# Will this change to a Trainium2 kernel pass its check?

The kernel runs 3 model parts in a row (retnet, hunyuan, clip) on the 8 cores of one Trainium2 chip. It is written with Tile and Bass and kept as a source tree under src/, which a build step joins into one file. The check builds it, runs it in the instruction-level simulator with the race detector on, and compares the outputs with a reference. The source before the change passes.

## The change

~~~diff
--- a/src/clip/start.py
+++ b/src/clip/start.py
@@ -69,7 +69,7 @@
 def first_norm(L, ch):
     for m in range(MT):
         last = {"sets": ("normed", ch.name)} if m == MT - 1 else {}
-        on_act = m % 3 == 1 if ch is CHUNKS[0] else m % 3 != 0
+        on_act = m % 3 != 0
         evacuate = ("act", 0.4) if on_act else ("dve", 0.25)
         yield Cost(("pe", 0.15), evacuate, bank="mm", needs=[("rows", ch.tiles[-1])], rank=4, **last)
         if m == 0:
--- a/src/common/memory.py
+++ b/src/common/memory.py
@@ -42,7 +42,7 @@
 88672   8288   hunyuan.qkv           retnet.more       hunyuan.attention
 97280   15936  hunyuan.scores        hunyuan.attention hunyuan.attention
 88992   17856  hunyuan.cross         hunyuan.query     hunyuan.cross
-88992   5632   hunyuan.down          hunyuan.up        hunyuan.down
+88992   1408   hunyuan.down          hunyuan.up        hunyuan.down
 208736  2112   hunyuan.o             hunyuan.down      hunyuan.down
 96160   2112   hunyuan.xb            hunyuan.up        hunyuan.up
 106848  4608   hunyuan.up            hunyuan.up        hunyuan.up
@@ -134,7 +134,8 @@
 hunyuan.bup    7
 hunyuan.up     0 1 2 3 4 5
 hunyuan.x2     6 7
-hunyuan.down   0 1 2 3 4 5
+hunyuan.down   0 1 2 3 4
+hunyuan.finish 5
 hunyuan.warm   6 7 2 4
 
 clip.mm        0 1 2
--- a/src/hunyuan/ffn.py
+++ b/src/hunyuan/ffn.py
@@ -71,12 +71,9 @@
     L.down_block.send(L.recv[tt][:], part[:], f"recv{tt}", rearrange="R p (S n) -> S p R n", sizes={"n": SL})
 @scoped
 def down_finish(L, tt):
-    add = L.nc.vector.tensor_tensor
-    r, o, t4 = L.recv[tt], L.o.next(), L.t4.next()
-    add(t4[:], r[:, 0:4, :], r[:, 4:8, :], ALU.add)
-    add(t4[:, 0:2, :], t4[:, 0:2, :], t4[:, 2:4, :], ALU.add)
-    add(t4[:, 0, :], t4[:, 0, :], t4[:, 1, :], ALU.add)
-    add(t4[:, 1, :], t4[:, 0, :], L.gsl[:], ALU.mult)
-    add(o[:], t4[:, 1, :], L.x2tok[:, tt, :], ALU.add)
+    r, o, gated = L.recv[tt], L.o.next(), L.gated.next()
+    total = summed(L, "finish", [P, SL], [(L.ident[:], r[:, c, :]) for c in range(8)])
+    L.nc.vector.tensor_tensor(gated[:], total[:], L.gsl[:], ALU.mult)
+    L.nc.vector.tensor_tensor(o[:], gated[:], L.x2tok[:, tt, :], ALU.add)
     L.handover.send(tt, o[:], f"rows{tt}")
 
--- a/src/hunyuan/layer.py
+++ b/src/hunyuan/layer.py
@@ -133,10 +133,10 @@
 def down(L):
     for tt in range(NT + 2):
         if tt >= 2:
-            yield Cost(("dve", 2.5), needs=[("recv", tt - 2)], sets=("landed", tt - 2), lag=5.0, rank=0)
+            yield Cost(("pe", 0.75), ("dve", 0.8), needs=[("recv", tt - 2)], sets=("landed", tt - 2), lag=5.0, rank=0)
             down_finish(L, tt - 2)
         if tt < NT:
-            yield Cost(("pe", 4.3), ("act", 0.6), sets=("recv", tt), lag=4.0 + tt, rank=0)
+            yield Cost(("pe", 4.3), ("act", 0.6), sets=("recv", tt), lag=4.5, rank=0)
             down_matmul(L, tt)
     yield Cost(("pool", 0.1), join=True)
     L.handover.all_sent()
--- a/src/hunyuan/plan.py
+++ b/src/hunyuan/plan.py
@@ -75,5 +75,5 @@
     ring = L.mem.ring
     L.hid = L.take("hid", "hid", [P, HT, NT, P], BF)
     L.part, L.u3 = ring("part", "part", [P, D], BF, 3), ring("up", "u3", [P, 8, HALF], F32, 3)
-    L.t4, L.o = ring("down", "t4", [P, 4, SL], F32, 2), ring("o", "o", [P, SL], BF, NT)
+    L.gated, L.o = ring("down", "gated", [P, SL], F32, 2), ring("o", "o", [P, SL], BF, NT)
 
~~~

## Review

The diff shrinks hunyuan.down from 5632 to 1408 bytes, moves bank 5 to hunyuan.finish, and rewrites down_finish with summed. Starting from the memory.py hunks: which regions and banks lie beside these, and how are lifetimes written in the table?

~~~text
$ cat -n src/common/memory.py | sed -n '20,99p'
20	111936  7264   retnet.turned         retnet.start      retnet.down
21	119200  11328  retnet.early          retnet.start      retnet.ffn
22	130528  16384  retnet.w_o            retnet.start      retnet.ffn
23	146912  16384  retnet.w_up           retnet.start      retnet.more
24	163296  24576  retnet.landing        retnet.start      retnet.attention
25	187872  24576  retnet.landing_late   retnet.start      retnet.ffn
26	
27	107264  3264   own_rows              retnet.down       hunyuan.qkv
28	186176  26112  handover.first        retnet.down       hunyuan.qkv
29	113632  16896  handover.second       hunyuan.down      clip.start
30	
31	256     33728  hunyuan.heads         hunyuan.qkv       hunyuan.cross
32	33984   384    hunyuan.rstd          hunyuan.cross     hunyuan.up
33	34560   13824  hunyuan.text          hunyuan.qkv       hunyuan.attention
34	34560   11072  hunyuan.own           hunyuan.query     hunyuan.up
35	45632   2112   hunyuan.x2tok         hunyuan.query     hunyuan.down
36	48384   30976  hunyuan.w_o           hunyuan.qkv       hunyuan.query
37	48384   16896  hunyuan.w_up          hunyuan.cross     hunyuan.up
38	65280   8448   hunyuan.part          hunyuan.up        hunyuan.down
39	79360   8448   hunyuan.residual      hunyuan.query     hunyuan.up
40	71424   1120   hunyuan.bias_rows     retnet.down       retnet.last
41	79360   7040   hunyuan.z             retnet.last       hunyuan.qkv
42	88672   8288   hunyuan.qkv           retnet.more       hunyuan.attention
43	97280   15936  hunyuan.scores        hunyuan.attention hunyuan.attention
44	88992   17856  hunyuan.cross         hunyuan.query     hunyuan.cross
45	88992   5632   hunyuan.down          hunyuan.up        hunyuan.down
46	208736  2112   hunyuan.o             hunyuan.down      hunyuan.down
47	96160   2112   hunyuan.xb            hunyuan.up        hunyuan.up
48	106848  4608   hunyuan.up            hunyuan.up        hunyuan.up
49	113632  5632   hunyuan.w_mod2        retnet.more       hunyuan.qkv
50	119264  11264  hunyuan.norm          retnet.down       hunyuan.qkv
51	113632  16896  hunyuan.gathered      hunyuan.query     hunyuan.up
52	130528  12672  hunyuan.keep          retnet.down       hunyuan.down
53	143200  16896  hunyuan.hT            retnet.last       hunyuan.qkv
54	163296  11616  hunyuan.w_qkv         retnet.ffn        hunyuan.qkv
55	143200  30976  hunyuan.w_co          hunyuan.attention hunyuan.cross
56	174880  2112   hunyuan.mixT          hunyuan.query     hunyuan.query
57	143200  16896  hunyuan.recv          hunyuan.down      hunyuan.down
58	174912  11264  hunyuan.w_mod01       retnet.ffn        retnet.last
59	176992  30976  hunyuan.w_cq          hunyuan.attention hunyuan.query
60	176992  16896  hunyuan.w_mod345      hunyuan.cross     hunyuan.cross
61	193888  5632   hunyuan.gate          hunyuan.cross     hunyuan.up
62	208736  2112   hunyuan.x1b           hunyuan.query     hunyuan.query
63	176992  16896  hunyuan.w_down        hunyuan.up        hunyuan.down
64	199520  9216   hunyuan.hid           hunyuan.up        hunyuan.down
65	
66	256     20480  clip.w_qkv            hunyuan.up        clip.layers
67	20736   2560   clip.masks            hunyuan.up        clip.layers
68	23296   2048   clip.small            hunyuan.up        clip.layers
69	25344   6400   clip.part             hunyuan.down      clip.layers
70	31744   2240   clip.first            hunyuan.up        clip.start
71	33984   10240  clip.normed           hunyuan.down      clip.start
72	33984   14208  clip.mlp              clip.layers       clip.layers
73	48384   25600  clip.w_up             clip.start        clip.layers
74	73984   12800  clip.h                hunyuan.down      clip.layers
75	86784   1920   clip.recv_c           hunyuan.down      clip.layers
76	88704   6400   clip.norm             clip.start        clip.layers
77	95328   2560   clip.voth             hunyuan.down      clip.layers
78	98272   7680   clip.w_o              hunyuan.up        clip.layers
79	105952  7680   clip.recv             hunyuan.down      clip.layers
80	113632  25600  clip.w_down           clip.layers       clip.layers
81	139232  19456  clip.softmax          clip.start        clip.layers
82	160096  15360  clip.yall             hunyuan.up        clip.layers
83	176992  7040   clip.heads            clip.start        clip.layers
84	184032  3200   clip.x                clip.start        clip.layers
85	187232  6400   clip.hid              clip.start        clip.layers
86	193888  5120   clip.koth             hunyuan.down      clip.layers
87	199520  7680   clip.y                clip.start        clip.layers
88	207200  4480   clip.norm2            clip.start        clip.layers
89	"""
90	BANKS = """
91	retnet.v       0 7 6 0 0 0
92	retnet.g       5 4 3 2 2 6
93	retnet.qk      2 1 2 6 1 3
94	retnet.st      2 7 1 7 5 7 2 4
95	retnet.mix     0 4 5 3 4 1
96	retnet.mixT    5 3 4 6 6 0
97	retnet.o       1 7 5 7 6 7
98	retnet.x1      5 3 2 3 2 7
99	retnet.u       4 5
~~~

Lines 45, 76 and 66 to 88 show hunyuan.down at 88992 until stage hunyuan.down, with clip.norm at 88704 from clip.start; the bank table begins at line 90. Reading on: which pools hold banks 5 and 0 to 4 around hunyuan.finish, and how are they placed?

~~~text
$ cat -n src/common/memory.py | sed -n '100,179p'
100	retnet.hidT    1 6 6 6 6 6
101	retnet.d       0 1 2 3
102	retnet.sum     7
103	
104	hunyuan.cond   7
105	hunyuan.mod    7 7 3
106	hunyuan.bqkv   6
107	hunyuan.heads  7
108	hunyuan.vec    6
109	hunyuan.turn   0 1 2
110	hunyuan.qk     3 4
111	hunyuan.v      5 6
112	hunyuan.turnqk 7
113	hunyuan.max    0 1 2 3 4 5 0 1 2 0 1 5
114	hunyuan.half   0 1
115	hunyuan.exp    2 4
116	hunyuan.row    7
117	hunyuan.pv     6
118	hunyuan.text   0 1
119	hunyuan.kv     4 5
120	hunyuan.textk  6
121	hunyuan.xown   1 2
122	hunyuan.mix    3
123	hunyuan.o      0 1 2
124	hunyuan.cq     0 1
125	hunyuan.cqn    2
126	hunyuan.cs     3 4 7 3 0 1 4 7
127	hunyuan.cturn  5
128	hunyuan.cpv    6
129	hunyuan.mix2   2
130	hunyuan.co     0 1 7
131	hunyuan.mean   3
132	hunyuan.var    4
133	hunyuan.gate   5 6 5
134	hunyuan.bup    7
135	hunyuan.up     0 1 2 3 4 5
136	hunyuan.x2     6 7
137	hunyuan.down   0 1 2 3 4 5
138	hunyuan.warm   6 7 2 4
139	
140	clip.mm        0 1 2
141	clip.s         3 4
142	clip.t         6 7
143	"""
144	AREAS = {name: (int(lo), int(size), STAGES.index(a), STAGES.index(b))
145	         for lo, size, name, a, b in (line.split() for line in PLAN.splitlines() if line)}
146	TURNS = {kind: [int(b) for b in banks] for kind, *banks in (line.split() for line in BANKS.splitlines() if line)}
147	def check():
148	    for name, (lo, size, a, b) in AREAS.items():
149	        assert 0 <= lo and lo + size <= END and lo % 32 == 0 and a <= b, name
150	        for other, (lo2, size2, a2, b2) in AREAS.items():
151	            apart = lo + size <= lo2 or lo2 + size2 <= lo or b < a2 or b2 < a
152	            assert other == name or apart, (name, other)
153	    assert all(0 <= b < 8 for banks in TURNS.values() for b in banks)
~~~

Line 137 shows hunyuan.down on banks 0 to 5 before the change, of which the diff takes away 5; in lines 140 to 142 clip.mm holds 0 1 2, clip.s 3 4 and clip.t 6 7. From the names in the diff: where are summed, bank turns, down_finish, recv, t4, gsl and ident defined and used in src?

~~~text
$ grep -rnE 'def summed|summed\(|TURNS|down_finish|down_matmul|\.t4\b|gsl|ident\b.*=|def ring|recv\[|L\.recv =|L\.recv\b' src
src/retnet/layer.py:23:    "x": lambda L, b: L.stream.hold([L.x1r[b]]), "p": lambda L, b: L.stream.hold([L.recv[b]]),
src/retnet/layer.py:46:    names = [f"x1_{b}" for b in later] + [f"part{b}" for b in L.recv]
src/retnet/layer.py:47:    L.ffn_block = open_block(L, [*(L.x1r[b] for b in later), *L.recv.values()], names)
src/retnet/project.py:16:    L.v_ps[b] = summed(L, "v", [P, DV], _contraction(L, b, L.wv))
src/retnet/project.py:18:    L.g_ps[b] = summed(L, "g", [P, DV], _contraction(L, b, L.wg))
src/retnet/plan.py:73:        L.recv[b] = L.take("ffn", f"recv{b}", [P, CORES, CW], BF)
src/retnet/ffn.py:10:    L.o_ps[b] = summed(L, "o", [P, CW], [(L.mr[b][:, h, j, :], L.wo[:, h, j, :]) for h in range(H) for j in range(NE)])
src/retnet/ffn.py:33:    L.u_ps[b] = summed(L, "u", [P, DV], [
src/retnet/ffn.py:44:        ps = summed(L, "d", [P, 512], [(L.hidT[b][:, j, :], L.wdn[j][:, n:n + 512]) for j in range(NE)])
src/retnet/ffn.py:46:    L.ffn_block.send(L.recv[b][:], part[:], f"part{b}", rearrange="R p (S n) -> S p R n", sizes={"n": CW})
src/retnet/ffn.py:48:    add, recv = L.nc.vector.tensor_tensor, L.recv[b]
src/retnet/ffn.py:50:        total = summed(L, "sum", [P, CW], [(L.ident[:], recv[:, c, :]) for c in range(CORES)])[:]
src/retnet/ffn.py:53:        add(out=t[:], in0=recv[:, 0:4, :], in1=recv[:, 4:8, :], op=ALU.add)
src/retnet/retention.py:20:    L.mix_ps[b] = summed(L, "mix", [P, DV], [(L.pT[b][:, d, :], L.V[b - d][:]) for d in range(b + 1)])
src/hunyuan/layer.py:13:    down_finish, down_matmul, gate_rows, own_gate, prepare_up, residual_rows, split_gate, up_first, up_second,
src/hunyuan/layer.py:128:    L.recv = [L.take("recv", "recv", [P, 8, SL], BF) for _ in range(NT)]
src/hunyuan/layer.py:132:    L.down_block = L.handover.open([f"{n}{tt}" for n in ("recv", "rows") for tt in range(NT)], also=L.recv)
src/hunyuan/layer.py:137:            down_finish(L, tt - 2)
src/hunyuan/layer.py:140:            down_matmul(L, tt)
src/hunyuan/text.py:20:    kv = summed(L, "kv", [P, 2, SL], [(L.memT[:, kt, 128 * i:128 * i + 128], L.wckv[:, :, kt, :]) for kt in range(8)])
src/hunyuan/plan.py:78:    L.t4, L.o = ring("down", "t4", [P, 4, SL], F32, 2), ring("o", "o", [P, SL], BF, NT)
src/hunyuan/ffn.py:32:    L.gsl = L.keep("gsl", [P, SL])
src/hunyuan/ffn.py:33:    L.nc.scalar.copy(L.gsl[:], L.gate[:, bass.ds(L.m.index(L.nc.scalar) * SL, SL)])
src/hunyuan/ffn.py:63:    _up_finish(L, summed(L, "up", [P, 8, HALF], [_up_term(L, 1, ht, kt) for kt in range(KT)]), 1, ht)
src/hunyuan/ffn.py:65:def down_matmul(L, tt):
src/hunyuan/ffn.py:71:    L.down_block.send(L.recv[tt][:], part[:], f"recv{tt}", rearrange="R p (S n) -> S p R n", sizes={"n": SL})
src/hunyuan/ffn.py:73:def down_finish(L, tt):
src/hunyuan/ffn.py:75:    r, o, t4 = L.recv[tt], L.o.next(), L.t4.next()
src/hunyuan/ffn.py:79:    add(t4[:, 1, :], t4[:, 0, :], L.gsl[:], ALU.mult)
src/common/products.py:7:def summed(L, kind, shape, terms):
src/common/arena.py:1:from src.common.memory import AREAS, END, TURNS, check
src/common/arena.py:14:        self.serial, self.turns = 0, dict.fromkeys(TURNS, 0)
src/common/arena.py:24:        bank, name = TURNS[kind][turn % len(TURNS[kind])], kind.replace(".", "_")
src/common/arena.py:36:    def ring(self, name, shape, dtype, n):
src/common/arena.py:58:    def ring(self, area, name, shape, dtype, n):
src/common/machine.py:11:        self.ident = identity(self, self.arena.area("ident"))
src/common/machine.py:20:        self.ident, self.stream = m.ident, m.stream
src/common/memory.py:146:TURNS = {kind: [int(b) for b in banks] for kind, *banks in (line.split() for line in BANKS.splitlines() if line)}
src/common/memory.py:153:    assert all(0 <= b < 8 for banks in TURNS.values() for b in banks)
src/common/tiles.py:13:    nc, ident = m.nc, area.take("ident", [P, P], BF)
(50 lines in all)
~~~

The grep showed that L.ident is a BF tile (tiles.py line 13) and that turns and rings live in src/common/arena.py, where line 24 picks the bank by turn. How does arena.py give out a bank, a ring slot and the bytes, and what waits guard reuse?

~~~text
$ cat -n src/common/arena.py | sed -n '1,75p'
1	from src.common.memory import AREAS, END, TURNS, check
2	from src.common.names import BF, F32, U16
3	BANK = 2048
4	def width(shape, dtype):
5	    size = 2 if dtype in (BF, U16) else 4
6	    for n in shape[1:]:
7	        size *= n
8	    return -(-size // 32) * 32
9	class Arena:
10	    def __init__(self, tc, stack):
11	        check()
12	        self.sbuf = stack.enter_context(tc.sbuf_pool(name="arena", bufs=1))
13	        self.psum = stack.enter_context(tc.psum_pool(name="banks", bufs=1))
14	        self.serial, self.turns = 0, dict.fromkeys(TURNS, 0)
15	    def area(self, name):
16	        return Area(self, name, *AREAS[name][:2])
17	    def place(self, name, shape, dtype, offset):
18	        self.serial += 1
19	        assert offset + width(shape, dtype) <= END, name
20	        return self.sbuf.tile(shape, dtype, name=f"{name}_{self.serial}", offset=offset)
21	    def bank(self, kind, shape, dtype):
22	        self.serial += 1
23	        turn, self.turns[kind] = self.turns[kind], self.turns[kind] + 1
24	        bank, name = TURNS[kind][turn % len(TURNS[kind])], kind.replace(".", "_")
25	        return self.psum.tile(shape, dtype, name=f"{name}_{self.serial}", offset=BANK * bank)
26	class Area:
27	    def __init__(self, arena, name, start, size):
28	        self.arena, self.name, self.start, self.size = arena, name, start, size
29	        self.taken = 0
30	    def at(self, name, shape, dtype, offset=0):
31	        assert offset + width(shape, dtype) <= self.size, (self.name, name, offset, self.size)
32	        return self.arena.place(name, shape, dtype, self.start + offset)
33	    def take(self, name, shape, dtype):
34	        offset, self.taken = self.taken, self.taken + width(shape, dtype)
35	        return self.at(name, shape, dtype, offset)
36	    def ring(self, name, shape, dtype, n):
37	        offset, size = self.taken, width(shape, dtype)
38	        self.taken += n * size
39	        return Ring(self, name, [offset + k * size for k in range(n)], shape, dtype)
40	class Ring:
41	    def __init__(self, area, name, places, shape, dtype):
42	        self.area, self.name, self.places, self.shape, self.dtype, self.turn = area, name, places, shape, dtype, 0
43	    def next(self, shape=None):
44	        place, self.turn = self.places[self.turn % len(self.places)], self.turn + 1
45	        return self.area.at(self.name, shape or self.shape, self.dtype, place)
46	class Tenant:
47	    def __init__(self, arena, layer):
48	        self.arena, self.layer, self.areas = arena, layer, {}
49	    def area(self, name):
50	        full = name if name in AREAS else f"{self.layer}.{name}"
51	        if full not in self.areas:
52	            self.areas[full] = self.arena.area(full)
53	        return self.areas[full]
54	    def take(self, area, name, shape, dtype=F32):
55	        return self.area(area).take(name, shape, dtype)
56	    def at(self, area, name, shape, dtype=F32, offset=0):
57	        return self.area(area).at(name, shape, dtype, offset)
58	    def ring(self, area, name, shape, dtype, n):
59	        return self.area(area).ring(name, shape, dtype, n)
60	    def bank(self, kind, shape, dtype=F32):
61	        return self.arena.bank(f"{self.layer}.{kind}", shape, dtype)
~~~

The first grep placed summed at line 7 of src/common/products.py, and the new down_finish depends on it. What tile shape, bank and matmul order does summed give for kind finish?

~~~text
$ cat -n src/common/products.py | sed -n '1,30p'
1	def product(m, out, terms, opens=True, closes=True, shared=False):
2	    terms = list(terms)
3	    for i, (lhs, rhs) in enumerate(terms):
4	        one = m.nc.tensor.matmul(
5	            out, lhs, rhs, start=opens and i == 0, stop=closes and i == len(terms) - 1, skip_group_check=shared)
6	    return one
7	def summed(L, kind, shape, terms):
8	    ps = L.bank(kind, shape)
9	    product(L, ps[:], terms)
10	    return ps
11	def products(m, sums):
12	    for out, lhs, rhs, first, last in sums:
13	        m.nc.tensor.matmul(out, lhs, rhs, start=first, stop=last, skip_group_check=True)
14	def turn(m, pairs):
15	    for dst, src in pairs:
16	        n = src.shape[0]
17	        one = m.nc.tensor.transpose(dst, src, m.ident[0:n, 0:n])
18	    return one
19	def turn_strided(L, ps, src, n, out=None):
20	    turn(L, [(ps[:, j, :], src[:, j::n]) for j in range(n)])
21	    if out is not None:
22	        L.nc.vector.tensor_copy(out=out[:], in_=ps[:])
23	def turn_blocks(L, ps, src, blocks):
24	    turn(L, [(ps[:, i, :], src[:, 128 * m:128 * m + 128]) for i, m in enumerate(blocks)])
25	def keep_warm(m, ps, const, n):
26	    for _ in range(n):
27	        m.nc.tensor.matmul(ps[:], const[:, 0:128], const[:, 0:ps.shape[1]], start=True, stop=True)
~~~

arena.py lines 21 to 25 place a PSUM tile at the bank of its kind's turn, without a private guard; products.py lines 1 to 10 issue one matmul per term into it, eight for the terms in the diff. From the layer.py hunk: what surrounds down, and what is emitted beside it?

~~~text
$ cat -n src/hunyuan/layer.py | sed -n '96,146p'
96	    L.gate = L.stream.gate("heads_arrived")
97	    L.wcq, plan_cq = plan_square(L, "w_cq")
98	    L.wco, plan_co = plan_square(L, "w_co")
99	    L.stream.prefetch("cross", [plan_cq, L.gate, plan_co[:4], plan_co[4:]])
100	    L.nc.scalar.preload_act_table_set("natural_log_exp_and_others")
101	def output(L):
102	    residual_tiles(L)
103	    run(L, ORDER_OUTPUT, STEPS)
104	def cross(L):
105	    own_tiles(L)
106	    L.cross_block = open_block(L, [L.m345, *L.cAll, L.rall, L.x2tok], "first0 first1 second rstd x2tok mod345")
107	    L.x2T = L.xpT
108	    cross_tiles(L)
109	    run(L, ORDER_CROSS, STEPS)
110	def second_norm(L):
111	    block = L.cross_block
112	    centre(L)
113	    for g in (0, 4, 8):
114	        gate_rows(L, g)
115	    for i, (k0, k1) in enumerate(((0, 3), (3, KT))):
116	        block.share(L.cAll[0][:, :, k0:k1, :], L.cT[:, 0, k0:k1, :], f"first{i}")
117	    deviation(L)
118	    block.share(L.rall[:], L.rstd[:], "rstd")
119	    block.share(L.cAll[1][:], L.cT[:, 1, :, :], "second")
120	    L.stream.later("w_down", plan_down(L), L.rall)
121	    L.nc.scalar.preload_act_table(ACTF.Gelu_apprx_tanh)
122	    ffn_tiles(L)
123	    finish_mod(L, L.m345[:, :, 0:2 * KT], 1, 3)
124	    prepare_up(L)
125	    own_gate(L)
126	def up(L):
127	    up_first(L, lambda: residual_rows(L))
128	    L.recv = [L.take("recv", "recv", [P, 8, SL], BF) for _ in range(NT)]
129	    for ht in range(HT):
130	        up_second(L, ht)
131	    L.handover = Handover(L, "handover.second", NT, SL)
132	    L.down_block = L.handover.open([f"{n}{tt}" for n in ("recv", "rows") for tt in range(NT)], also=L.recv)
133	def down(L):
134	    for tt in range(NT + 2):
135	        if tt >= 2:
136	            yield Cost(("dve", 2.5), needs=[("recv", tt - 2)], sets=("landed", tt - 2), lag=5.0, rank=0)
137	            down_finish(L, tt - 2)
138	        if tt < NT:
139	            yield Cost(("pe", 4.3), ("act", 0.6), sets=("recv", tt), lag=4.0 + tt, rank=0)
140	            down_matmul(L, tt)
141	    yield Cost(("pool", 0.1), join=True)
142	    L.handover.all_sent()
~~~

Lines 133 to 142 show down as a generator of Cost steps with needs, sets and lag, closing with a pool step marked join. From Cost in the diff: where is it consumed, and which clip generators are merged with down?

~~~text
$ grep -rnE 'Cost\(|class Cost|\.lag\b|\.rank\b|\.join\b|merge|interleave|down\(|first_norm|all_sent|class Handover|"landed"|"rows"|bank=' src
src/retnet/layer.py:59:    L.handover.all_sent()
src/hunyuan/layer.py:120:    L.stream.later("w_down", plan_down(L), L.rall)
src/hunyuan/layer.py:132:    L.down_block = L.handover.open([f"{n}{tt}" for n in ("recv", "rows") for tt in range(NT)], also=L.recv)
src/hunyuan/layer.py:133:def down(L):
src/hunyuan/layer.py:136:            yield Cost(("dve", 2.5), needs=[("recv", tt - 2)], sets=("landed", tt - 2), lag=5.0, rank=0)
src/hunyuan/layer.py:139:            yield Cost(("pe", 4.3), ("act", 0.6), sets=("recv", tt), lag=4.0 + tt, rank=0)
src/hunyuan/layer.py:141:    yield Cost(("pool", 0.1), join=True)
src/hunyuan/layer.py:142:    L.handover.all_sent()
src/hunyuan/loads.py:37:def plan_down(L):
src/hunyuan/qkv.py:12:    L.before.merge_moments(tt, st[:, 0:2], L.triples[:])
src/schedule.py:35:    clip.both_layers(C, hunyuan.down(H), H.handover)
src/common/handover.py:9:class Handover:
src/common/handover.py:26:    def merge_moments(self, b, mv, triples):
src/common/handover.py:34:    def all_sent(self):
src/common/handover.py:35:        self.block.all_sent("sent", len(self.sources), self.sources)
src/common/handover.py:48:            yield Cost(("dma", 0.1), needs=[("landed", b)])
src/common/order.py:18:        tag = fn.__name__ + "_".join(str(a) for a in args if isinstance(a, (int, str)))
src/common/exchange.py:29:    def all_sent(self, sent, n, sources):
src/common/arms.py:15:        self.rank, self.die = self.core % GROUP, self.core // GROUP
src/common/arms.py:51:            dsts = [me.dst(h[:, me.rank], me.peer(j)) for j in range(GROUP) if j != me.rank]
src/common/arms.py:52:            return dict(srcs=[h[:, me.rank]], dsts=dsts)
src/common/arms.py:56:            mates = [(me.rank + d) % GROUP for d in range(1, GROUP)]
src/common/arms.py:57:            return dict(pieces=[([src[:, j]], [me.dst(dst[:, (me.rank - j) % GROUP - 1], me.peer(j))]) for j in mates])
src/common/planner.py:2:class Cost:
src/common/planner.py:4:        self, *ops, join=False, side=False, bank=None, banks=1, hold=None, keep=False, free=False,
src/common/planner.py:7:        self.ops, self.join, self.side, self.hold = ops, join, side, hold
src/common/planner.py:9:        self.needs, self.sets, self.lag, self.rank = needs, sets, lag, rank
src/common/planner.py:37:        return self.ranks[at] if at < len(self.ranks) else self.cost.rank
src/common/planner.py:53:        at = max([s.done + HOP if c.join or c.side else s.ready, *(self.events[e] for e in c.needs)])
src/common/planner.py:61:            options = [(at, s.rank(self.block), s.place, s) for s in able if (at := self.start_of(s)) < NEVER]
src/common/planner.py:90:            self.events[c.sets] = t + c.lag
src/common/tiles.py:3:    names = " ".join("abcdef"[: len(ap.shape) - 1])
src/common/tiles.py:6:    names = " ".join("abcdef"[: len(ap.shape) - 2])
src/clip/norm.py:12:    yield Cost(("act", act(cols)), ("pe", 0.35), join=True, bank="t", keep=True, rank=1)
src/clip/norm.py:16:    yield Cost(("dve", dve(cols * 1.2)), ("act", act(cols)), join=True, free=True, hold=0, rank=1)
src/clip/norm.py:21:    yield Cost(("pe", 0.35), ("dve", 8 * dve(no, 0.14)), join=True, bank="t", rank=1)
src/clip/norm.py:27:    yield Cost(("pool", 0.1 + cols / 500), rank=1)
src/clip/norm.py:30:    yield Cost(("dve", 2 * dve(cols * 1.1)), join=True, rank=1)
src/clip/norm.py:36:    yield Cost(("pool", 0.1 + MT * ch.own / 500), join=True, rank=4, needs=[("cols", VECTORS[name][0])])
src/clip/norm.py:41:    yield Cost(("pe", mm(cols)), bank="t", keep=True, rank=1)
(85 lines in all)
~~~

schedule.py line 35 runs clip.both_layers with hunyuan.down(H) as its second argument; planner.py line 4 carries bank, banks and hold, and line 9 stores lag. Following the call to clip's layer file: how are the streams merged, and which bank budgets does clip set?

~~~text
$ cat -n src/clip/layer.py | sed -n '25,100p'
25	        yield send_cost(("v", l, name), ch, RINGS_KV)
26	        swap(L, ch, l, 1)
27	        yield from project_q(L, ch, l)
28	        yield from attend(L, ch, l)
29	        yield from project_out(L, ch, l)
30	        yield send_cost(("po", l, name), ch, RINGS)
31	        scatter_partials(L, ch, "a")
32	        yield from reduce_partials(L, ch, "a", ("po", l, name))
33	        yield from layer_norm(L, ch, l, 1)
34	        yield send_cost(("hm", l, name), ch, RINGS)
35	        all_gather(L, ch, "m")
36	        yield from add_bias(L, ch, l, "b_down")
37	        yield from ffn_up(L, ch, l, ("hm", l, name))
38	        yield from ffn_down(L, ch, l)
39	        yield send_cost(("pd", l, name), ch, RINGS)
40	        scatter_partials(L, ch, "m")
41	        yield from reduce_partials(L, ch, "m", ("pd", l, name))
42	        if l + 1 < LAYERS:
43	            yield from layer_norm(L, ch, l + 1, 0)
44	            yield send_cost(("ha", l + 1, name), ch, RINGS)
45	            all_gather(L, ch, "a")
46	            yield from add_bias(L, ch, l + 1, "b_o")
47	            yield Cost(("pool", 0.0), needs=[("ha", l + 1, name)])
48	    yield from finish(L, ch)
49	def prefetch(L):
50	    first_weights(L)
51	    loads = [mask_load(L), *first_gain_loads(L)]
52	    for table, queue in ((1, "small"), (0, "own"), (2, "own")):
53	        loads += vector_loads(L, table, queue)
54	    L.stream.load(loads)
55	def prepare(L):
56	    pe = L.nc.tensor
57	    L.rank_pe = pe.snap(L.m.index(pe) % GROUP)
58	    make_constants(L)
59	    stream_tiles(L)
60	    head_tiles(L)
61	    spread_first_gains(L)
62	def open_up(L):
63	    yield Cost(("pool", 0.1), needs=[("recv", 1)])
64	    open_exchanges(L)
65	    yield Cost(("pool", 1.0), needs=[("recv", 5)], sets="free")
66	    clear_heads(L)
67	def both_layers(L, before, handover):
68	    L.rows = handover.rows
69	    L.plan.events |= dict.fromkeys((("vec", 1), ("vec", 2), ("w_k", 0), ("w_v", 0), ("w_q", 0)), 0.0)
70	    first = [("before", before), ("stores", handover.stores()), ("rows", normalise_rows(L)), ("open", open_up(L))]
71	    chunks = [(ch.name, chunk_strand(L, ch)) for ch in CHUNKS]
72	    L.plan.run([*first, ("w", weight_strand(L)), *chunks, ("v", spread_vectors(L))])
73	    L.exchanges.settle()
~~~

Line 72 merges down with strands, and no bank budget is set there; open_up sets free after recv 5, an event whose lag the diff shortens. Which steps need free, who takes clip.norm, softmax and norm2 over hunyuan bytes, and what does kind down hold?

~~~text
$ grep -rnE '"free"|\("rows"|"norm2?"|"softmax"|"(down|clip\.mm|mm|hv|s)", \[|bank\("(down|mm|s|t)"|chunk_strand|def (tiles|open_exchanges|clear_heads|stream_tiles|head_tiles|norm_tiles|all_sent|stores|send|settle|opened?)\b|sets=\("rows|\.events\b|join_events' src
src/retnet/layer.py:58:def settle(L):
src/hunyuan/layer.py:71:    "turn": turn_tiles, "qkv": qkv_matmul, "norm": qkv_norm, "own": share_own_rows, "index": read_index,
src/hunyuan/plan.py:23:def head_tiles(L):
src/hunyuan/plan.py:39:def norm_tiles(L):
src/hunyuan/plan.py:40:    L.xh = L.mem.ring("norm", "xh", [P, D], BF, 4)
src/hunyuan/ffn.py:68:        d = L.bank("down", [P, 512])
src/common/handover.py:17:    def send(self, b, src, name):
src/common/handover.py:34:    def all_sent(self):
src/common/handover.py:46:    def stores(self):
src/common/exchange.py:24:    def send(self, dst, src, name, sent=None, alone=False, **how):
src/common/exchange.py:29:    def all_sent(self, sent, n, sources):
src/common/arms.py:30:    def settle(self, left=0):
src/common/arms.py:37:    def send(self, kind, build, mask, sources, landing, increments, receivers=range(CORES)):
src/common/planner.py:47:        self.events, self.marks, self.mark, self.now = {}, [(0.0, None)], None, 0.0
src/common/planner.py:53:        at = max([s.done + HOP if c.join or c.side else s.ready, *(self.events[e] for e in c.needs)])
src/common/planner.py:60:            able = [s for s in strands if s.cost is not None and all(e in self.events for e in s.cost.needs)]
src/common/planner.py:90:            self.events[c.sets] = t + c.lag
src/clip/norm.py:13:    xb, ps = L.scratch("ln_x", ch), L.bank("t", [P, no])
src/clip/norm.py:22:    ps = L.bank("t", [P, no])
src/clip/norm.py:43:    ps = L.bank("t", [P, MT, ch.own])
src/clip/config.py:39:    def tiles(self):
src/clip/output.py:8:    banks = [L.bank("t", [ch.own, 5 * P], BF) for _ in range(2)]
src/clip/layer.py:14:def chunk_strand(L, ch):
src/clip/layer.py:65:    yield Cost(("pool", 1.0), needs=[("recv", 5)], sets="free")
src/clip/layer.py:69:    L.plan.events |= dict.fromkeys((("vec", 1), ("vec", 2), ("w_k", 0), ("w_v", 0), ("w_q", 0)), 0.0)
src/clip/layer.py:70:    first = [("before", before), ("stores", handover.stores()), ("rows", normalise_rows(L)), ("open", open_up(L))]
src/clip/layer.py:71:    chunks = [(ch.name, chunk_strand(L, ch)) for ch in CHUNKS]
src/clip/start.py:51:    ps = L.bank("t", [P, MT, no])
src/clip/start.py:61:            yield Cost(("dve", 2.0), ("pool", 0.5), ("dve", 0.6), needs=[("landed", tt)], rank=4, sets=("rows", tt))
src/clip/start.py:74:        yield Cost(("pe", 0.15), evacuate, bank="mm", needs=[("rows", ch.tiles[-1])], rank=4, **last)
src/clip/start.py:78:        ps = L.bank("mm", [P, ch.n])
src/clip/project.py:25:    L.ps = summed(L, "mm", [rows, n], [(w[:, m, cols:cols + rows], h[:, :, m, :]) for m in range(MT)])
src/clip/project.py:30:        yield from project(L, ch, l, "w_k", i * P, needs=[("cols", 1), "free"])
src/clip/project.py:52:        ps = summed(L, "mm", [s.n, QKV], [(hv[:, m, s.q0:s.q0 + s.n], w[:, m, :]) for m in range(MT)])
src/clip/project.py:72:        ps = L.bank("mm", [P, count, n])
src/clip/exchanges.py:11:def open_exchanges(L):
src/clip/plan.py:10:    "smask": ("softmax", [P, 640], F32, 4), "rowmax": ("softmax", [P, 8], F32, 8),
src/clip/plan.py:17:        "normed": ("normed", [P, DIM], BF, 2), "probs": ("softmax", [P, keys], BF, live),
src/clip/plan.py:19:        "ln_c": ("norm", own, F32, 1), "ln_cg": ("norm", own, F32, 1),
src/clip/plan.py:20:        "ln_x": ("norm2", own, BF, 1), "ln_sq": ("norm2", own, BF, 1),
(51 lines in all)
~~~

project.py line 30 makes K wait for free; each tile of kind down that ffn.py line 68 takes is [P, 512], one bank. clip.s on bank 4 could spill into bank 5, which the diff gives to hunyuan.finish and no clip kind names. Who takes clip.s, how wide, and where do its keys come from?

~~~text
$ grep -rnE '\.bank\(|bank="s"|"s", |summed\(|keys\b|KEYS|MT\b.*=|DIM\b.*=|QKV\b.*=|CHUNKS *=|Chunk\(' src/clip
src/clip/norm.py:13:    xb, ps = L.scratch("ln_x", ch), L.bank("t", [P, no])
src/clip/norm.py:22:    ps = L.bank("t", [P, no])
src/clip/norm.py:25:    nc.vector.tensor_scalar(var, ps[:], 1.0 / DIM, EPS, op0=ALU.mult, op1=ALU.add)
src/clip/norm.py:31:    nc.vector.scalar_tensor_tensor(cg[:], along(rstd, 1, MT), SCALE, cg[:], op0=ALU.mult, op1=ALU.mult)
src/clip/norm.py:36:    yield Cost(("pool", 0.1 + MT * ch.own / 500), join=True, rank=4, needs=[("cols", VECTORS[name][0])])
src/clip/norm.py:43:    ps = L.bank("t", [P, MT, ch.own])
src/clip/config.py:4:DIM = 1280
src/clip/config.py:5:MT = DIM // P
src/clip/config.py:10:QKV = HEADS * HD
src/clip/config.py:41:CHUNKS = (
src/clip/config.py:42:    Chunk("a", 0, (Sub(128, 0, 0, 0),)),
src/clip/config.py:43:    Chunk("b", 1, (Sub(128, 256, 0, 0),)),
src/clip/config.py:44:    Chunk("c", 2, (Sub(64, 512, 0, 0),)),
src/clip/output.py:8:    banks = [L.bank("t", [ch.own, 5 * P], BF) for _ in range(2)]
src/clip/output.py:22:    yield Cost(("dve", dve(MT * ch.own)), join=True, rank=1)
src/clip/layer.py:69:    L.plan.events |= dict.fromkeys((("vec", 1), ("vec", 2), ("w_k", 0), ("w_v", 0), ("w_q", 0)), 0.0)
src/clip/start.py:48:        ("pe", 0.4 * len(ch.tiles)), ("act", act(MT * no)), bank="t", rank=6, needs=[("landed", ch.tiles[-1])],
src/clip/start.py:51:    ps = L.bank("t", [P, MT, no])
src/clip/start.py:78:        ps = L.bank("mm", [P, ch.n])
src/clip/project.py:10:    yield Cost(("pool", 0.1 + MT * ch.n / 1200), join=True, rank=2)
src/clip/project.py:23:    yield Cost(("pe", mm(n, MT)), ("act", act(n, 0.19)), bank="mm", needs=needs, rank=3, **more)
src/clip/project.py:25:    L.ps = summed(L, "mm", [rows, n], [(w[:, m, cols:cols + rows], h[:, :, m, :]) for m in range(MT)])
src/clip/project.py:48:        yield Cost(("pe", mm(QKV, MT)), ("act", act(QKV, 0.1)), bank="mm", needs=needs, rank=3)
src/clip/project.py:52:        ps = summed(L, "mm", [s.n, QKV], [(hv[:, m, s.q0:s.q0 + s.n], w[:, m, :]) for m in range(MT)])
src/clip/project.py:72:        ps = L.bank("mm", [P, count, n])
src/clip/exchanges.py:26:    keys = [(L.t[f"kown_{ch.name}"][:], L.t[f"koth{l}_{ch.name}"][:])]
src/clip/exchanges.py:27:    return keys, [v_tiles(L, ch, s, l)[:2] for s in ch.subs]
src/clip/exchanges.py:29:    keys, values = kv_moves(L, ch, l)
src/clip/exchanges.py:31:    return [b for _, b in keys], whole
src/clip/plan.py:15:    keys, live, turned = ((256, 4, 512), (512, 4, 1024), (640, 2, 640))[ch.index]
src/clip/plan.py:17:        "normed": ("normed", [P, DIM], BF, 2), "probs": ("softmax", [P, keys], BF, live),
src/clip/plan.py:29:        self.plan = Planner({kind: len(TURNS["clip." + kind]) for kind in ("mm", "s", "t")}, PRIORITY, BLOCK)
src/clip/attention.py:17:                    keys = slots_of(L.t[f"{side}_{c.name}"][lo:lo + HD, blk, :], r)
src/clip/attention.py:19:                    product(L, ps[i * s.n:(i + 1) * s.n, a:a + r.n], [(q[lo:lo + HD, blk, s.q0:s.q0 + s.n], keys)])
src/clip/attention.py:46:        ("act", len(groups) * act(width, 0.28)), bank="s", banks=len(groups) * per_group, hold=1,
src/clip/attention.py:52:        main = L.bank("s", [rows, min(width, 512)])
src/clip/attention.py:53:        banks.append((main, L.bank("s", [rows, width - 512]) if width > 512 else None))
src/clip/attention.py:86:    ps = L.bank("t", [P, tiles, cols], BF)
src/clip/attention.py:106:    out = summed(L, "mm", [rows, cols], terms)
src/clip/ffn.py:12:                ("pe", mm(n, MT)), bank=None if i else "mm", keep=not i, needs=[arrival, ("w_up", l)], rank=5
(44 lines in all)
~~~

attention.py lines 52 and 53 cap clip.s at 512 F32 columns, one bank, so bank 5 stays clear of it. start.py line 48 needs landed only, an event now earlier. Which tiles do these start steps write, and does first_norm hand its bank and engine back in order?

~~~text
$ cat -n src/clip/start.py | sed -n '34,92p'
34	    blocks = L.ident[:].rearrange("p (j g t) -> p g j t", g=DIES, t=BLK)
35	    picked = blocks[:, bass.ds(die, 1)].rearrange("p o j t -> p (o j) t")
36	    dve.tensor_copy(table[:, 1, :].rearrange("p (j t) -> p j t", t=BLK), picked)
37	    L.die_pick, flat = table[:, 1, :], table[:].rearrange("p a t -> p (a t)")
38	    L.own_pick = {}
39	    for n, i in ((P, 0), (P, 1), (HD, 0)):
40	        own = n // GROUP
41	        L.own_pick[n, i] = tile("small", f"own{n}_{i}", [P, own], BF)
42	        dve.tensor_copy(L.own_pick[n, i][:], flat[:, bass.ds(rank * own + HD * (1 - i), own)])
43	    dve.memset(L.t["mask_run"][:, 0:256], 0.0)
44	    L.rank_dve = rank
45	def first_residual(L, ch):
46	    no = ch.own
47	    yield Cost(
48	        ("pe", 0.4 * len(ch.tiles)), ("act", act(MT * no)), bank="t", rank=6, needs=[("landed", ch.tiles[-1])],
49	        sets=("residual", ch.name),
50	    )
51	    ps = L.bank("t", [P, MT, no])
52	    for m in range(MT):
53	        cols = slice(m * P, (m + 1) * P)
54	        product(L, ps[:, m, :], [(L.rows(tt, DIM)[:, cols], L.own_pick[ch.n, i][:]) for i, tt in enumerate(ch.tiles)])
55	    x = L.tile("x", f"x_{ch.name}", [P, MT, no], F32)
56	    L.nc.scalar.copy(x[:], ps[:])
57	def normalise_rows(L):
58	    nc, L.normed = L.nc, {}
59	    for ch in CHUNKS:
60	        for tt in ch.tiles:
61	            yield Cost(("dve", 2.0), ("pool", 0.5), ("dve", 0.6), needs=[("landed", tt)], rank=4, sets=("rows", tt))
62	            rows = L.rows(tt, DIM)
63	            stats, mv, var, rstd = (L.scratch(name)[:] for name in ("fn_stats", "fn_mv", "fn_var", "fn_rstd"))
64	            row_moments(L, stats, mv, rows, 4)
65	            nc.vector.tensor_scalar(var, mv[:, 1:2], EPS, None, op0=ALU.add)
66	            rsqrt_pool(L, rstd, var, L.neghalf[:])
67	            L.normed[tt] = L.scratch("normed", ch)
68	            normalised(L, L.normed[tt][:], rows, mv[:, 0:1], rstd)
69	def first_norm(L, ch):
70	    for m in range(MT):
71	        last = {"sets": ("normed", ch.name)} if m == MT - 1 else {}
72	        on_act = m % 3 == 1 if ch is CHUNKS[0] else m % 3 != 0
73	        evacuate = ("act", 0.4) if on_act else ("dve", 0.25)
74	        yield Cost(("pe", 0.15), evacuate, bank="mm", needs=[("rows", ch.tiles[-1])], rank=4, **last)
75	        if m == 0:
76	            h = L.chunk_tile("part", "h0", ch, [P, GROUP, MT, ch.own], BF)
77	            gain, bias = L.t["first_cols"][:, 0], L.t["first_cols"][:, 1]
78	        ps = L.bank("mm", [P, ch.n])
79	        for i, tt in enumerate(ch.tiles):
80	            product(L, ps[:, HD * i:HD * (i + 1)], [(L.normed[tt][:, m:m + MT * (P - 1) + 1:MT], L.die_pick)])
81	        src = ps[:].rearrange("p (r t) -> p r t", r=GROUP)
82	        one = affine(L, on_act, h[:, :, m, :], src, gain[:, m:m + 1], bias[:, m:m + 1])
83	        if not on_act:
84	            L.plan.mark = one
85	def first_gain_loads(L):
86	    raw = L.tile("first", "first_raw", [P, 2, MT], BF)
87	    return [Load(raw[:, i, :], L.ins[n][0].rearrange("(p m) -> p m", m=MT), "small") for i, n in enumerate(("g_a", "b_a"))]
88	def spread_first_gains(L):
89	    L.nc.vector.tensor_copy(L.tile("small", "first_cols", [P, 2, MT], F32)[:], L.t["first_raw"][:])
~~~

first_residual puts clip.x at 184032, inside hunyuan.w_down (176992 to 193888); first_norm sets plan.mark just on its vector steps, now fewer for the first chunk. Where does first_residual stand in its strand, and what reads mark, residual and normed?

~~~text
$ grep -rnE 'first_residual|from first_norm|"residual"|"normed", |\.marks?\b|weight_strand|^HOP|^BLOCK|^PRIORITY|\("w_up"|\.events\b|"free"|open_exchanges|clear_heads|needs=\[\("(ha|normed|cols)|def start_of|follow|add_dep' src
src/retnet/plan.py:62:    L.wup = L.take("w_up", "wup", [P, CORES, NJ, DV], BF)
src/hunyuan/plan.py:56:    L.xpT, L.x1T = (L.take("residual", n, [P, KT, OWN]) for n in ("xpT", "x1T"))
src/common/planner.py:39:HOP = 0.08
src/common/planner.py:47:        self.events, self.marks, self.mark, self.now = {}, [(0.0, None)], None, 0.0
src/common/planner.py:49:        over = [(end, ins) for end, ins in self.marks if ins is not None and end <= self.now]
src/common/planner.py:51:    def start_of(self, s):
src/common/planner.py:53:        at = max([s.done + HOP if c.join or c.side else s.ready, *(self.events[e] for e in c.needs)])
src/common/planner.py:60:            able = [s for s in strands if s.cost is not None and all(e in self.events for e in s.cost.needs)]
src/common/planner.py:90:            self.events[c.sets] = t + c.lag
src/common/planner.py:91:        self.marks.append((t, None))
src/common/planner.py:94:        self.marks[-1] = (t, self.mark)
src/clip/norm.py:34:    L.plan.mark = nc.vector.tensor_tensor(own, cg[:], along(bias, 2, no), op=ALU.add)
src/clip/norm.py:36:    yield Cost(("pool", 0.1 + MT * ch.own / 500), join=True, rank=4, needs=[("cols", VECTORS[name][0])])
src/clip/config.py:62:BLOCK = 8
src/clip/config.py:63:PRIORITY = {
src/clip/layer.py:4:from src.clip.exchanges import RINGS, RINGS_KV, all_gather, open_exchanges, scatter_partials, send_cost, swap
src/clip/layer.py:6:from src.clip.loads import first_weights, spread_vectors, vector_loads, weight_strand
src/clip/layer.py:9:from src.clip.plan import clear_heads, head_tiles, stream_tiles
src/clip/layer.py:12:    first_gain_loads, first_norm, first_residual, make_constants, mask_load, normalise_rows, spread_first_gains,
src/clip/layer.py:16:    yield from first_norm(L, ch)
src/clip/layer.py:17:    yield from first_residual(L, ch)
src/clip/layer.py:47:            yield Cost(("pool", 0.0), needs=[("ha", l + 1, name)])
src/clip/layer.py:64:    open_exchanges(L)
src/clip/layer.py:65:    yield Cost(("pool", 1.0), needs=[("recv", 5)], sets="free")
src/clip/layer.py:66:    clear_heads(L)
src/clip/layer.py:69:    L.plan.events |= dict.fromkeys((("vec", 1), ("vec", 2), ("w_k", 0), ("w_v", 0), ("w_q", 0)), 0.0)
src/clip/layer.py:72:    L.plan.run([*first, ("w", weight_strand(L)), *chunks, ("v", spread_vectors(L))])
src/clip/start.py:45:def first_residual(L, ch):
src/clip/start.py:49:        sets=("residual", ch.name),
src/clip/start.py:67:            L.normed[tt] = L.scratch("normed", ch)
src/clip/start.py:71:        last = {"sets": ("normed", ch.name)} if m == MT - 1 else {}
src/clip/start.py:84:            L.plan.mark = one
src/clip/project.py:30:        yield from project(L, ch, l, "w_k", i * P, needs=[("cols", 1), "free"])
src/clip/project.py:32:        L.plan.mark = nc.scalar.activation(kown[:, i, :], L.ps[:], ACTF.Identity, bias=L.col("b_k01", l)[:, i:i + 1])
src/clip/project.py:53:        L.plan.mark = L.nc.scalar.copy(own, ps[:])
src/clip/project.py:62:        L.plan.mark = nc.scalar.activation(q[:, i, :], L.ps[:], ACTF.Identity, bias=L.col("b_q01", l)[:, i:i + 1])
src/clip/project.py:79:        L.plan.mark = L.nc.scalar.copy(dst, src)
src/clip/exchanges.py:11:def open_exchanges(L):
src/clip/plan.py:17:        "normed": ("normed", [P, DIM], BF, 2), "probs": ("softmax", [P, keys], BF, live),
src/clip/plan.py:35:        self.rings["normed", "c"] = self.rings["normed", "a"]
(49 lines in all)
~~~

The grep showed first_residual after first_norm in the chunk strand (layer.py lines 16 and 17), plan.mark used by planner.py lines 47 to 94, and c sharing a's normed ring (plan.py line 35); line 94 copies mark into marks and line 49 reads marks, but no printed line reads residual. Bytes, bank 5 and widths are closed; planned order of down_matmul(5) and first_residual stays open, as do remote waits. Does the check pass?

## Verdict

1. The change sums recv on the tensor engine into bank 5, shrinks hunyuan.down, sets the recv lag to 4.5 (longer for tt 0, shorter for tt 1 to 5) and gives more first-chunk norm evacuations to the scalar engine.
2. Ring size: hunyuan.o is 2112 bytes for NT BF slots, and recv has 16896 bytes; with SL 176 and NT 6, one gated slot is 704 bytes and two are 1408, so arena.py line 31 holds. Closed.
3. Bank 5: each tile of kind down is [P, 512] (ffn.py line 68), and the kind takes turns on banks 0 to 4; clip.mm, clip.s and clip.t name 0 to 4, 6 and 7 (memory.py lines 140 to 142), and attention.py lines 52 and 53 cap clip.s at 512 columns. No overlap; closed.
4. Sum: products.py lines 1 to 10 open and close one group of eight terms; ident is BF (tiles.py line 13). Values likely agree with the old additions.
5. Earlier events: clip.x at 184032 lies in hunyuan.w_down (176992 to 193888), and first_residual needs landed only. It follows first_norm, ten steps after rows of the chunk (layer.py lines 16 and 17), while down has rank 0, so down_matmul(5) is likely emitted first. This weighs most and is open, as planner.py's body was not read.
6. K waits for free (project.py line 30). The receive semaphore's wait on the tensor engine and plan.mark's reader were not read; both are open and likely harmless.

Forecast: passes.

## The check

~~~text
tile_stack_retnet_hunyuan_clip_b.py: 49 modules, 2892 lines
Relative error of output 0 in the simulator: 4.580e-03
Relative error of output 1 in the simulator: 5.369e-03
Relative error of output 2 in the simulator: 6.729e-03
1 passed
~~~

## What the pass rests on

The kernel passed with the errors 4.580e-03, 5.369e-03 and 6.729e-03, so the order left open came out safe. The earlier grep placed start_of and the events in src/common/planner.py. How does the planner choose the next step from ranks and events, and what do marks do?

~~~text
$ cat -n src/common/planner.py | sed -n '25,97p'
25	        self.busy = round(self.busy * left + self.WINDOW * (1 - left), 9)
26	        self.warm = self.warm or self.busy > self.HIGH
27	        self.end = start + took
28	        return took
29	class Strand:
30	    def __init__(self, name, steps, place, ranks):
31	        self.name, self.steps, self.place, self.ranks = name, steps, place, ranks
32	        self.ready = self.done = 0.0
33	        self.holding, self.index = [], 0
34	        self.cost = next(steps, None)
35	    def rank(self, block):
36	        at = self.index // block
37	        return self.ranks[at] if at < len(self.ranks) else self.cost.rank
38	NEVER = 1e9
39	HOP = 0.08
40	SLACK = 0.2
41	class Planner:
42	    def __init__(self, banks, priority, block):
43	        self.banks = {tag: [[0.0] for _ in range(n)] for tag, n in banks.items()}
44	        self.priority, self.block = priority, block
45	        self.clock = dict.fromkeys(("pe", "act", "dve", "pool", "dma", "ring"), 0.0)
46	        self.array = ArrayClock()
47	        self.events, self.marks, self.mark, self.now = {}, [(0.0, None)], None, 0.0
48	    def due(self):
49	        over = [(end, ins) for end, ins in self.marks if ins is not None and end <= self.now]
50	        return max(over, key=lambda m: m[0])[1] if over else None
51	    def start_of(self, s):
52	        c = s.cost
53	        at = max([s.done + HOP if c.join or c.side else s.ready, *(self.events[e] for e in c.needs)])
54	        if not c.side:
55	            at = max(at, self.clock[c.ops[0][0]])
56	        return max(at, *(cell[0] for cell in self.banks[c.bank][:c.banks])) if c.bank else at
57	    def run(self, strands):
58	        strands = [Strand(n, g, i, self.priority.get(n, ())) for i, (n, g) in enumerate(strands)]
59	        while True:
60	            able = [s for s in strands if s.cost is not None and all(e in self.events for e in s.cost.needs)]
61	            options = [(at, s.rank(self.block), s.place, s) for s in able if (at := self.start_of(s)) < NEVER]
62	            if not options:
63	                stuck = [(s.name, s.cost.needs) for s in strands if s.cost is not None]
64	                assert not stuck, stuck
65	                break
66	            first = min(options)[0]
67	            at, _, _, s = min((o for o in options if o[0] <= first + SLACK), key=lambda o: (o[1], o[0], o[2]))
68	            self.step(s, at)
69	    def step(self, s, at):
70	        c, t, held = s.cost, at, NEVER
71	        for i, (engine, cost) in enumerate(c.ops):
72	            t = max(t + (HOP if i else 0), self.clock[engine])
73	            t += self.array.run(t, cost) if engine == "pe" else cost
74	            self.clock[engine] = t
75	            if i == (len(c.ops) - 1 if c.hold is None else c.hold):
76	                held = t
77	        if c.bank:
78	            taken = [[NEVER if c.keep else held] for _ in range(c.banks)]
79	            self.banks[c.bank] = self.banks[c.bank][c.banks:] + taken
80	            s.holding += taken if c.keep else []
81	        if c.free:
82	            for cell in s.holding:
83	                cell[0] = held
84	            s.holding = []
85	        if not c.side:
86	            s.ready = at
87	        s.done = max(s.done, t)
88	        self.now = at
89	        if c.sets:
90	            self.events[c.sets] = t + c.lag
91	        self.marks.append((t, None))
92	        s.cost = next(s.steps, None)
93	        s.index += 1
94	        self.marks[-1] = (t, self.mark)
~~~

planner.py lines 51 to 67 take, among the steps that can start within 0.2 of the earliest, the lowest rank and then the earliest start; due at line 48 reads the marks. The printed planner lines choose the order of the steps and name no semaphore, so the arrival of recv needs a guard of its own. From down_block.send in ffn.py line 71: what does exchange.py make the reader of recv wait for?

~~~text
$ cat -n src/common/exchange.py | sed -n '1,60p'
1	from contextlib import ExitStack
2	from src.common.names import CHIP
3	from src.common.tiles import rows, slots
4	RING, STREAMS = 36, 4
5	class Exchange:
6	    def __init__(self, m):
7	        self.m, self.scope, self.opened = m, ExitStack(), 0
8	        m.stack.push(self.scope)
9	    def open(self, landing, names, **how):
10	        self.scope.close()
11	        how = dict(stream=f"turn{self.opened % STREAMS}" if self.opened else "first") | how
12	        cc = self.scope.enter_context(self.m.tc.collective(
13	            replica_groups=CHIP, sems=len(names) if self.opened else RING, shared_outs=[t[:] for t in landing], **how))
14	        self.opened += 1
15	        return Block(self.m, cc, names)
16	def open_block(L, landing, names, **how):
17	    return L.m.exchange.open(landing, names.split() if isinstance(names, str) else names, **how)
18	class Block:
19	    def __init__(self, m, cc, names):
20	        self.m, self.cc = m, cc
21	        self.slots = dict(zip(names, list(cc.sems)[-len(names):]))
22	    def share(self, dst, src, name, **how):
23	        self.send(slots(dst), rows(src), name, repeat="R p f -> S p R f", **how)
24	    def send(self, dst, src, name, sent=None, alone=False, **how):
25	        slot, local = self.slots[name], self.slots.get(sent)
26	        inc = self.cc.remote_dma_broadcast_einops(dst, src, remote_sem=slot, local_sem=local, **how)
27	        self.cc.wait_inc(slot, inc, acquire=[dst], block_collective=alone)
28	        self.trigger = self.cc.last_trigger
29	    def all_sent(self, sent, n, sources):
30	        inc = self.m.nc.gpsimd.remote_dma_broadcast_local_sem_inc
31	        self.cc.wait_inc(
32	            self.slots[sent], n * inc, acquire_for_writing=[t[:] for t in sources], block_collective=True)
~~~

exchange.py line 27 calls wait_inc on the slot of the name, with the landing tile as the acquired buffer. Where is wait_inc defined in lib/concourse/tile.py, and does it accept a call that acquires something else or nothing?

~~~text
$ grep -rnE 'def wait_inc|acquire=|acquire_for_writing|acquire:' lib/concourse/tile.py
(library or docs, not printed)
~~~

The grep pointed to lib/concourse/tile.py line 727, where wait_inc is defined with both lists defaulting to empty (lines 732 and 733). Reading there: what does the call do with an empty acquire list, does it refuse it, and what stays unordered then?

~~~text
$ cat -n lib/concourse/tile.py | sed -n '727,806p'
(library or docs, not printed)
~~~

The docstring in tile.py says that a core's later accesses of a buffer listed in acquire, which peers write, are held until the arrivals; it lists further waits as well. The remaining point: does anything in lib/concourse refuse a landing buffer that is read without being acquired, or an empty list?

~~~text
$ grep -rnE 'unacquired|not acquired|never acquired|without acquir|must name|needs? (a|an|at least one) (buffer|acquire)|names no buffer|acquires? nothing|nothing to acquire|potentially conflicting|class RaceCondition' lib/concourse
(library or docs, not printed)
~~~

No printed line of that grep refuses an unacquired landing buffer; race_detector.pyi line 41 only declares RaceCondition. With recv now read by matmuls on the tensor engine, the acquire of recv at exchange.py line 27 is the guard to remove: does the kernel fail when the marker for the recv names acquires the sent part instead?

The acquire at src/common/exchange.py line 27 makes the new identity matmuls of down_finish wait until the parts of the 8 cores have landed in recv. The printed planner lines use needs and lag to choose the next step and name no semaphore. With the acquire moved to the source for the recv names, the count is still announced, but the tensor engine reads recv right after its own sends, unordered with the peers' remote writes, so it should meet bytes of an older tensor or race with them.

~~~diff
--- a/src/common/exchange.py
+++ b/src/common/exchange.py
@@ -24,7 +24,7 @@
     def send(self, dst, src, name, sent=None, alone=False, **how):
         slot, local = self.slots[name], self.slots.get(sent)
         inc = self.cc.remote_dma_broadcast_einops(dst, src, remote_sem=slot, local_sem=local, **how)
-        self.cc.wait_inc(slot, inc, acquire=[dst], block_collective=alone)
+        self.cc.wait_inc(slot, inc, acquire=[src if name.startswith("recv") else dst], block_collective=alone)
         self.trigger = self.cc.last_trigger
     def all_sent(self, sent, n, sources):
         inc = self.m.nc.gpsimd.remote_dma_broadcast_local_sem_inc
~~~

The build likely succeeds; the simulator then stops at a finish matmul reading recv, most likely with bytes potentially conflicting with an older tensor of that memory, otherwise with RaceCondition between that read and a peer's remote write.

~~~text
tile_stack_retnet_hunyuan_clip_b.py: 49 modules, 2892 lines
E   concourse.bass_interp.WorkerRaceCondition: Worker process crashed during simulation: 1 (exit code 1), 2 (exit code 1), 4 (exit code 1), 5 (exit code 1), 7 (exit code 1)
E   Worker 1 raised bass_rust.RaceCondition: Multi-core race on recv_676_4445: prior op issued by core 0, current op issued by core 0 (detected on core 0)
E   READ(recv_676_4445) without proper synchronization with prior op WRITE(recv_676_4445) that updates collective_2_88 to 18, but this READ only waited on collective_2_88 >= 16.
E   Prior Instruction I-4641 :  PL RemoteDMABroadcastHostgenTriggerAnt wait:S[monotonic_253]>=R[Pool_monotonic_253_cnt] out=[dt.bfloat16@recv_676_4445_set:[[1408, 128], [1, 1408]]] in=[dt.bfloat16@part_744_4616_set:[[1408, 128], [1, 1408]]] contiguous_bytes=352 remote_sem=143 remote_sem_name=collective_2_88 local_sem_update=SyncUpdate(sync_type='semaphore', id=193, ant_name='DMAHOSTGEN3_88', update_mode='sem-add-imm', update_value=16, update_reg=None) src_stride_d=352 src_stride_i=262144 src_stride_j=0 dst_stride_s=352 dst_stride_i=262144 dst_stride_j=0 dim_i=128 dim_j=1 dst_shared=False cce=0 cce_dtype=0 replica_group_size=8 port_peer_only=False  layer=timed_kernel/hunyuan_ffn__down_matmul0
E   Current Instruction I-4691 :  PE Matmult wait:S[DMAHOSTGEN3_88]>=160 out=[dt.float32@hunyuan_finish_762_4690_set:[[176, 128], [1, 176]]] in=[dt.bfloat16@recv_676_4445_set:[[1408, 128], [1, 176]], dt.bfloat16@ident_1_100_set:[[128, 128], [1, 128]]] start_tensor_calc=True stop_tensor_calc=False tile_size=(128, 128) tile_position=(0, 0) ldweights=False  layer=timed_kernel/hunyuan_ffn__down_finish0
E   Prior WRITE AP: PhysicalAccessPattern(ap=[[1408, 128], [1, 176]], offset=0, dtype=dt.bfloat16, dynamic_ap_info=None, memref='recv_676_4445', memsetref='recv_676_4445_set', shape_register=None, bass_ap=None)
E   Current READ AP: PhysicalAccessPattern(ap=[[1408, 128], [1, 176]], offset=0, dtype=dt.bfloat16, dynamic_ap_info=None, memref='recv_676_4445', memsetref='recv_676_4445_set', shape_register=None, bass_ap=None)
E   Shadow view of prior WRITE:3271
E   Shadow view of current READ:3271
E   Prior Instruction Traceback:
E     File "test_sim_stack_retnet_hunyuan_clip_b.py", line 1161, in test_tile_stack_retnet_hunyuan_clip_b
E       _rtest()
E     File "test_sim_stack_retnet_hunyuan_clip_b.py", line 867, in test_tile_stack_retnet_hunyuan_clip_b
E       _ret = tile_stack_retnet_hunyuan_clip_b_kernel(tc, ins, outs)
E     File "src/main.py:24, in tile_stack_retnet_hunyuan_clip_b_kernel
E       schedule__third_layer(H, C)
E     File "src/schedule.py:35, in schedule__third_layer
E       clip_layer__both_layers(C, hunyuan_layer__down(H), H.handover)
E     File "src/clip/layer.py:72, in clip_layer__both_layers
E       L.plan.run([*first, ("w", clip_loads__weight_strand(L)), *chunks, ("v", clip_loads__spread_vectors(L))])
E     File "src/common/planner.py:68, in run
E       self.step(s, at)
E     File "src/common/planner.py:92, in step
E       s.cost = next(s.steps, None)
E     File "src/hunyuan/layer.py:140, in hunyuan_layer__down
E       hunyuan_ffn__down_matmul(L, tt)
E     File "src/common/order.py:20, in step
E       return fn(L, *args, **kw)
E     File "src/hunyuan/ffn.py:71, in hunyuan_ffn__down_matmul
E       L.down_block.send(L.recv[tt][:], part[:], f"recv{tt}", rearrange="R p (S n) -> S p R n", sizes={"n": hunyuan_config__SL})
E     File "src/common/exchange.py:26, in send
E       inc = self.cc.remote_dma_broadcast_einops(dst, src, remote_sem=slot, local_sem=local, **how)
E     File "concourse/tile.py", line 989, in remote_dma_broadcast_einops
E     File "concourse/bass.py", line 830, in remote_dma_broadcast_einops
E   Current Instruction Traceback:
E     File "test_sim_stack_retnet_hunyuan_clip_b.py", line 1161, in test_tile_stack_retnet_hunyuan_clip_b
E       _rtest()
E     File "test_sim_stack_retnet_hunyuan_clip_b.py", line 867, in test_tile_stack_retnet_hunyuan_clip_b
...
E     File "src/common/products.py:4, in common_products__product
E       one = m.nc.tensor.matmul(
E   caused by RuntimeError: in instruction I-4691: OpDebugInfo(OpDebugInfoData { op_name: None, tensorizer_id: None, filename: Some("tile_stack_retnet_hunyuan_clip_b.py"), lineno: Some(709), bass_funcname: Some("common_products__product"), kernel_name: Some("test_tile_stack_retnet_hunyuan_clip_b:timed_kernel/hunyuan_ffn__down_finish0"), 
E   (The other workers' errors are in this exception's `raised`, and on stderr.)
1 failed
~~~

## Why

The changed down_finish reads recv in matmuls with L.ident, accumulating in bank 5, which the clip lines of the bank table do not name. The change leaves src/common/exchange.py line 27 alone: for the recv names it passes recv as the acquired buffer, and the kernel passed. With part acquired there instead, worker 1 raised RaceCondition: finish matmul I-4691 read recv having waited on collective_2_88 for 16, while write I-4641 updates it to 18. That run bears out the acquire; no run isolates bank 5, the 1408-byte ring, the lag or the evacuation split.

The forecast of that run put potentially conflicting bytes first; the report named a race with core 0's own broadcast.

In these runs, down_finish's reads of recv held where the arrival marker acquired recv, and raced where it acquired part.

Read before the verdict: src/common/memory.py:20-99, src/common/memory.py:100-179, src/common/arena.py:1-75, src/common/products.py:1-30, src/hunyuan/layer.py:96-146, src/clip/layer.py:25-100, src/clip/start.py:34-92.
